# Will this change to a Trainium2 kernel pass its check?

The kernel runs 3 model parts in a row (retnet, hunyuan, clip) on the 8 cores of one Trainium2 chip. It is written with Tile and Bass and kept as a source tree under src/, which a build step joins into one file. The check builds it, runs it in the instruction-level simulator with the race detector on, and compares the outputs with a reference. The source before the change passes.

## The change

~~~diff
--- a/src/common/memory.py
+++ b/src/common/memory.py
@@ -137,7 +137,7 @@
 hunyuan.bup    7
 hunyuan.up     0 1 2 3 4 5
 hunyuan.x2     6 7
-hunyuan.warm   6 7 2 6
+hunyuan.warm   6 7 6 6 7 2
 
 clip.mm        0 1 2
 clip.s         3 4
--- a/src/hunyuan/config.py
+++ b/src/hunyuan/config.py
@@ -26,9 +26,9 @@
 S00 S01 S02 warm3 R0 S10 S11 S12 E00 R1 M200 E01 M210 M201 E02 M211 M202 E10 M212 E11 V00 R2 M300 E12 V01 M310 M301
 E20 M311 V02 M302 E21 M312 V10 V11 R3 E22 V12 X0 E30 V20 E31 V21 E32 V22 V30 V31 V32 X1
 """
-ORDER_OUTPUT = "text kv0 kn0 kv1 kn1 vecs gateo base mix0 warm3 mix1 gain share open o0 o4 o8"
+ORDER_OUTPUT = "text kv0 kn0 kv1 kn1 vecs gateo base warm2 mix0 warm5 mix1 gain share open o0 o4 o8"
 ORDER_CROSS = """
-cq0 bco cq1 cn0 cs0 cq2 cn1 cs1 cq3 cn2 ct0 late cs2 cv0 cn3 ct1 cs3 cv1 ct2 modx land tx0 cv2 ct3
+cq0 bco cq1 cn0 cs0 cq2 cn1 cs1 cq3 cn2 ct0 late cs2 cv0 cn3 ct1 cs3 cv1 ct2 modx land warm2 tx0 cv2 ct3
 modf co0 cv3 tx5 co5 tx8 warm1 co8
 """
 PARTS = {0: 5, 5: 8, 8: KT}
--- a/src/hunyuan/layer.py
+++ b/src/hunyuan/layer.py
@@ -19,7 +19,7 @@
     plan_wqkv, square,
 )
 from src.hunyuan.mod import (
-    mod_finish, mod_matvec, silu_cond, spread_qkv_bias, turn_early_vectors, turn_head_vectors, turn_vectors,
+    Matvec, mod_finish, mod_matvec, silu_cond, spread_qkv_bias, turn_early_vectors, turn_head_vectors, turn_vectors,
 )
 from src.hunyuan.output import o_group, residual_base, share_own_rows, turn_mix
 from src.hunyuan.plan import (
@@ -57,6 +57,14 @@
     part = L.keep("part_" + name, [P, every.shape[2]])
     mod_matvec(L, pieces, cols, part[:])
     block.share(every[:], part[:], name)
+def modulate_first(L, n):
+    if n == 0:
+        L.first_mod = Matvec(L, L.wm01, [slice(t, D, KT) for t in range(KT)])
+    L.first_mod.part(n)
+    if n + 1 == L.first_mod.parts:
+        part = L.keep("part_mod01", [P, L.m01.shape[2]])
+        L.first_mod.total(part[:])
+        L.before.block.share(L.m01[:], part[:], "mod01")
 def finish_first(L, _):
     L.mod01 = L.keep("mod01", [P, 22])
     mod_finish(L, L.m01[:], L.mod01[:], L.b01[:])
@@ -79,7 +87,7 @@
     "w": first_weights, "small": small_loads, "wo": second_weights, "sq": first_square, "store": store_early, "begin": begin, "heads": lambda L, _: head_tiles(L), "tables": begin_norm, "cond": lambda L, _: silu_cond(L),
     "early": lambda L, _: turn_early_vectors(L), "bias": lambda L, _: spread_qkv_bias(L),
     "gains": lambda L, _: turn_head_vectors(L),
-    "mod": lambda L, _: modulate(L, L.wm01, [slice(t, D, KT) for t in range(KT)], L.before.block, L.m01, "mod01"),
+    "mod": modulate_first,
     "finish": finish_first, "mo": ln_moments, "rs": ln_rstd, "apply": ln_apply,
     "turn": turn_tiles, "qkv": qkv_matmul, "norm": qkv_norm, "own": share_own_rows, "index": read_index,
     "modo": lambda L: modulate(L, L.wm2, COLS[0:KT], L.heads_block, L.m2, "mod2"), "qk": qk_turn, "max": early_max,
--- a/src/hunyuan/mod.py
+++ b/src/hunyuan/mod.py
@@ -20,14 +20,26 @@
 def two_parts(L, out, v):
     L.nc.vector.tensor_copy(out[:, :, 0], v)
     L.nc.vector.tensor_tensor(out[:, :, 1], v, out[:, :, 0], ALU.subtract)
+class Matvec:
+    def __init__(self, L, pieces, cols):
+        self.L, self.pieces, self.cols = L, pieces, cols
+        self.ps = L.bank("mod", [P, len(pieces) * len(cols), 2])
+    @property
+    def parts(self):
+        return 2 * len(self.pieces)
+    def part(self, n):
+        (k, i), cols = divmod(n, len(self.pieces)), self.cols
+        height = (128, 48)[k]
+        products(self.L, [(self.ps[:, i * len(cols) + j, :], self.pieces[i][k][:, c], self.L.sil[0:height, k, :], n + j == 0, k == 1)
+                          for j, c in enumerate(cols)])
+    def total(self, out):
+        self.L.nc.vector.tensor_reduce(out, self.ps[:], AXX, ALU.add)
 @scoped
-def mod_matvec(L, pieces, cols, part):
-    n = len(cols)
-    ps = L.bank("mod", [P, len(pieces) * n, 2])
-    for k, height in ((0, 128), (1, 48)):
-        products(L, [(ps[:, i * n + j, :], w[k][:, c], L.sil[0:height, k, :], i + j + k == 0, k == 1)
-                     for i, w in enumerate(pieces) for j, c in enumerate(cols)])
-    L.nc.vector.tensor_reduce(part, ps[:], AXX, ALU.add)
+def mod_matvec(L, pieces, cols, out):
+    matvec = Matvec(L, pieces, cols)
+    for n in range(matvec.parts):
+        matvec.part(n)
+    matvec.total(out)
 def mod_finish(L, every, dst, bias):
     L.nc.vector.tensor_reduce(dst, every.rearrange("p r t -> p t r"), AXX, ALU.add)
     L.nc.vector.tensor_tensor(dst, dst, bias, ALU.add)
--- a/src/schedule.py
+++ b/src/schedule.py
@@ -5,8 +5,8 @@
 from src.hunyuan.plan import modulation_tiles
 from src.retnet import layer as retnet
 BETWEEN = """
-r:x3 h:w0 h:begin0 h:small0 h:sq0 r:D0 r:X5 r:x2 r:x4 r:x5 r:n2 r:U2 h:index h:cond0 r:D1 r:F0 r:t2 r:n3 h:mod0 r:U3 h:wo0 r:D2 r:F1 r:t3 r:n4
-h:mo0 r:U4 h:store0 h:heads0 h:early0 h:bias0 r:D3 h:gains0 r:F2 r:t4 r:n5 h:mo1 r:U5
+r:x3 h:w0 h:begin0 h:small0 h:sq0 r:D0 r:X5 r:x2 r:x4 r:x5 r:n2 r:U2 h:index h:cond0 r:D1 h:mod0 r:F0 r:t2 r:n3 r:U3
+h:mod1 h:wo0 r:D2 h:mod2 r:F1 r:t3 r:n4 h:mod3 h:mo0 r:U4 h:store0 h:heads0 h:early0 h:bias0 r:D3 h:gains0 r:F2 r:t4 r:n5 h:mo1 r:U5
 """
 LAST = """
 h:store1 h:tables0 h:rs0 h:rs1 r:D4 h:apply0 h:apply1 r:t5 h:finish0 r:D5 r:F3 h:turn0 r:F4 h:mo2 h:rs2
~~~

## Review

The change splits the first modulation product into four parts, moves its start earlier, and alters warm-up entries and the bank list of hunyuan.warm. The diff places the warm list in src/common/memory.py near line 140. This look asks how PSUM banks are assigned to names.

~~~text
$ cat -n src/common/memory.py | sed -n '95,174p'
95	retnet.qk      2 1 2 6 1 3
96	retnet.pre     0 5
97	retnet.st      2 7 1 7 5 7 2 4
98	retnet.mix     0 4 5 3 4 1
99	retnet.mixT    5 3 4 6 6 0
100	retnet.o       1 7 5 7 6 7
101	retnet.x1      5 3 2 3 2 7
102	retnet.u       4 5
103	retnet.hidT    1 6 6 6 6 6
104	retnet.d       0 1 2 3
105	retnet.sum     7
106	
107	hunyuan.cond   7
108	hunyuan.mod    7 7 3
109	hunyuan.bqkv   6
110	hunyuan.heads  7
111	hunyuan.vec    6
112	hunyuan.turn   0 1 2
113	hunyuan.qk     3 4
114	hunyuan.v      5 6
115	hunyuan.turnqk 7
116	hunyuan.max    0 1 2 3 4 5 0 1 2 0 1 5
117	hunyuan.half   0 1
118	hunyuan.exp    2 4
119	hunyuan.row    7
120	hunyuan.pv     6
121	hunyuan.text   0 1
122	hunyuan.kv     4 5
123	hunyuan.textk  6
124	hunyuan.xown   1 2
125	hunyuan.mix    3
126	hunyuan.o      0 1 2
127	hunyuan.cq     0 1
128	hunyuan.cqn    2
129	hunyuan.cs     3 4 7 3 0 1 4 7
130	hunyuan.cturn  5
131	hunyuan.cpv    6
132	hunyuan.mix2   2
133	hunyuan.co     0 1 7
134	hunyuan.mean   3
135	hunyuan.var    4
136	hunyuan.gate   5
137	hunyuan.bup    7
138	hunyuan.up     0 1 2 3 4 5
139	hunyuan.x2     6 7
140	hunyuan.warm   6 7 2 6
141	
142	clip.mm        0 1 2
143	clip.s         3 4
144	clip.t         6 7 5
145	"""
146	AREAS = {name: (int(lo), int(size), STAGES.index(a), STAGES.index(b))
147	         for lo, size, name, a, b in (line.split() for line in PLAN.splitlines() if line)}
148	TURNS = {kind: [int(b) for b in banks] for kind, *banks in (line.split() for line in BANKS.splitlines() if line)}
149	def check():
150	    for name, (lo, size, a, b) in AREAS.items():
151	        assert 0 <= lo and lo + size <= END and lo % 32 == 0 and a <= b, name
152	        for other, (lo2, size2, a2, b2) in AREAS.items():
153	            apart = lo + size <= lo2 or lo2 + size2 <= lo or b < a2 or b2 < a
154	            assert other == name or apart, (name, other)
155	    assert all(0 <= b < 8 for banks in TURNS.values() for b in banks)
~~~

The diff uses L.bank, scoped and warm entries. This look asks where in src the warm steps are defined and the bank method is used.

~~~text
$ grep -rnE 'warm|def bank|def scoped|\.bank\(' src
src/retnet/start.py:3:from src.common.products import keep_warm, product, turn
src/retnet/start.py:13:    v, g = ([L.bank(kind, [P, DV]) for _ in FIRST] for kind in "vg")
src/retnet/start.py:14:    qk = [L.bank("qk", [P, 4, P]) for _ in range(2)]
src/retnet/start.py:110:        warm = lambda n: keep_warm(L, self.g[0], L.ones, n)
src/retnet/start.py:111:        warm(WARM[0])
src/retnet/start.py:113:        warm(WARM[1])
src/retnet/start.py:121:                warm(int(i))
src/retnet/start.py:139:        ps = L.bank("pre", [P, NB, P], BF)
src/retnet/project.py:10:            L.qk_ps[b] = L.bank("qk", [P, 4, P])
src/retnet/ffn.py:18:    ps = L.bank("x1", [P, NJ, P], BF)
src/retnet/ffn.py:39:    turn_strided(L, L.bank("hidT", [P, NE, P], BF), L.hid[b], NE, L.hidT[b])
src/retnet/retention.py:7:    L.st_ps[b] = [L.bank("st", [P, 4, P]) for _ in range(b // 4 + 1)]
src/retnet/retention.py:40:    turn_strided(L, L.bank("mixT", [P, NE, P], BF), L.mixg[b], NE, L.mixT[b])
src/hunyuan/cross.py:10:    acc = L.bank("cq", [P, 4, OWN])
src/hunyuan/cross.py:26:    ss = L.bank("cqn", [OWN, 4])
src/hunyuan/cross.py:34:        s = L.bank("cs", [OWN, 2, M_TXT])
src/hunyuan/cross.py:47:    tp = L.bank("cturn", [P, 8, OWN], BF)
src/hunyuan/cross.py:53:    pv, pt = L.bank("cpv", [OWN, 4, E + 1]), L.turned[g]
src/hunyuan/cross.py:60:    tp, m1 = L.bank("mix2", [P, 8, OWN], BF), PARTS[m0]
src/hunyuan/cross.py:67:        L.co_ps = [L.bank("co", [P, 4, OWN]) for _ in range(3)]
src/hunyuan/cross.py:77:    mean = L.bank("mean", [P, OWN])
src/hunyuan/cross.py:86:    var = L.bank("var", [P, OWN])
src/hunyuan/config.py:26:S00 S01 S02 warm3 R0 S10 S11 S12 E00 R1 M200 E01 M210 M201 E02 M211 M202 E10 M212 E11 V00 R2 M300 E12 V01 M310 M301
src/hunyuan/config.py:29:ORDER_OUTPUT = "text kv0 kn0 kv1 kn1 vecs gateo base mix0 warm3 mix1 gain share open o0 o4 o8"
src/hunyuan/config.py:32:modf co0 cv3 tx5 co5 tx8 warm1 co8
src/hunyuan/output.py:14:        tp = L.bank("xown", [P, 8, OWN], BF)
src/hunyuan/output.py:19:    tp = L.bank("mix", [P, KT, HALF], BF)
src/hunyuan/output.py:26:    acc = L.bank("o", [P, 4, OWN])
src/hunyuan/layer.py:87:    "warm": lambda L, n: L.warm(n), "text": text_turn,
src/hunyuan/layer.py:137:    L.warm(1)
src/hunyuan/text.py:15:        tp = L.bank("text", [P, 4, 256], BF)
src/hunyuan/text.py:31:    tq = L.bank("textk", [P, 2, 2, 128], BF)
src/hunyuan/plan.py:4:from src.common.products import keep_warm
src/hunyuan/plan.py:15:    def warm(self, n):
src/hunyuan/plan.py:16:        keep_warm(self, self.bank("warm", [P, 512]), self.ones, n)
src/hunyuan/mod.py:8:    c = L.bank("cond", [P, 2])
src/hunyuan/mod.py:26:    ps = L.bank("mod", [P, len(pieces) * n, 2])
src/hunyuan/mod.py:42:    ps = L.bank("bqkv", [P, 2, 512])
src/hunyuan/attention.py:8:    s, n, q0 = L.bank(kind, [P, 512]), keys.stop - keys.start, 128 * (3 * hf + i)
src/hunyuan/attention.py:12:    u, row, neg = L.units[n], L.bank("row", [P, 384]), L.negb.next()
(76 lines in all)
~~~

plan.py lines 15 and 16 define the warm method over one bank. This look asks what the layer class and its keep method rest on.

~~~text
$ cat -n src/hunyuan/plan.py | sed -n '1,78p'
1	from src.common.arena import Tenant
2	from src.common.machine import Layer
3	from src.common.names import BF, F32, P
4	from src.common.products import keep_warm
5	from src.common.tiles import filled
6	from src.hunyuan.config import D, E, EPS, H, HALF, HT, KT, M_TXT, NT, OWN, SL, T
7	PER_TILE = "st xn acc qn kn kz wqkv squared weights turned"
8	class Hunyuan(Layer):
9	    def __init__(self, m, ins, out):
10	        super().__init__(m, Tenant(m.arena, "hunyuan"), ins, out)
11	        for name in PER_TILE.split():
12	            setattr(self, name, {})
13	    def keep(self, name, shape, dtype=F32):
14	        return self.take("keep", name, shape, dtype)
15	    def warm(self, n):
16	        keep_warm(self, self.bank("warm", [P, 512]), self.ones, n)
17	def modulation_tiles(L):
18	    L.m01, L.m2, L.m345 = (L.keep(f"mall{n}", [P, 8, n]) for n in (22, 11, 33))
19	def constants(L):
20	    L.ones = filled(L.nc.vector, L.keep("ones", [P, 512], BF), 1.0)
21	    L.eps = filled(L.nc.vector, L.keep("eps", [P, 1]), EPS)
22	    L.modT = L.keep("modT", [P, 66])
23	def head_tiles(L):
24	    nc = L.nc
25	    L.qT, L.kT = (L.take("qkv", n, [P, 2, T], BF) for n in ("qT", "kT"))
26	    L.V = L.take("qkv", "V", [P, NT, 2, E + 1], BF)
27	    nc.gpsimd.memset(L.qT[64:128, :, :], 0.0)
28	    nc.gpsimd.memset(L.kT[64:128, :, :], 0.0)
29	    nc.gpsimd.memset(L.kT[96:97, :, :], 1.0)
30	    nc.gpsimd.memset(L.V[:, :, :, E:E + 1], 1.0)
31	def exchanged_tiles(L):
32	    take, ring = (lambda *how: L.take("heads", *how)), (lambda *how: L.mem.ring("heads", *how))
33	    L.Kall = take("Kall", [P, 8, 2, M_TXT], BF)
34	    L.Vall = take("Vall", [P, 8, 2, 2, E + 1], BF)
35	    L.mixg = [take(f"mixg{hf}", [HALF, 8, SL], BF) for hf in range(2)]
36	    L.ztext, L.zntext = ring("ztext", [P, 4, E], F32, 2), ring("zntext", [P, 4, E], BF, 2)
37	    L.xown = take("xown", [OWN, 8, *L.before.slot], L.before.dtype)
38	    L.u = ring("u", [P, 4, OWN], F32, 2)
39	def norm_tiles(L):
40	    L.xh = L.mem.ring("norm", "xh", [P, D], BF, 4)
41	    L.lnst = L.mem.ring("keep", "lnst", [P, 3], F32, 4)
42	    L.triples = filled(L.nc.vector, L.keep("triples", [P, 6 * -(-KT // 2) * 2]), P // 2)
43	def qkv_tiles(L):
44	    L.hT = L.take("hT", "hT", [P, KT, T], BF)
45	    L.z, L.zn = L.mem.ring("z", "z", [P, 4, E], F32, 3), L.mem.ring("z", "zn", [P, 4, E], BF, 4)
46	    L.sq, L.ss = L.mem.ring("keep", "sq", [P, E], BF, 2), L.mem.ring("keep", "ss", [P, 4], F32, 4)
47	def attention_tiles(L):
48	    ring = L.mem.ring
49	    L.pt, L.mix = ring("scores", "pt", [P, NT, 384], BF, 3), ring("scores", "mix", [P, 3, SL], BF, 2)
50	    L.neg, L.negb = ring("keep", "neg", [P, 3, 2], F32, 4), ring("keep", "negb", [P, 3], BF, 4)
51	    L.rec = ring("keep", "rec", [P, 3], F32, 2)
52	    L.units = [{"id": (hf, h), "neg": L.neg.next()} for hf in range(2) for h in range(2)]
53	    for hf in range(2):
54	        L.units[2 * hf]["mix"] = L.units[2 * hf + 1]["mix"] = L.mix.next()
55	def residual_tiles(L):
56	    L.xpT, L.x1T = (L.take("residual", n, [P, KT, OWN]) for n in ("xpT", "x1T"))
57	    L.x1b, L.mixT = (L.take(n, n, [P, KT, OWN], BF) for n in ("x1b", "mixT"))
58	def cross_tiles(L):
59	    L.qc = L.take("own", "qc", [E, H, OWN], BF)
60	    take, ring = (lambda *how: L.take("cross", *how)), (lambda *how: L.mem.ring("cross", *how))
61	    L.p, L.cpt = ring("p", [OWN, 4, M_TXT], BF, 2), ring("cpt", [P, 8, OWN], BF, 2)
62	    L.mix2, L.mix2T = take("mix2", [OWN, H, E], BF), take("mix2T", [P, KT, OWN], BF)
63	    L.q2 = ring("q2", [E, 4, OWN], BF, 2)
64	    L.x2b, L.csq = take("x2b", [P, KT, OWN], BF), take("csq", [P, 2, KT, HALF], BF)
65	    L.cneg, L.crec = (L.mem.ring("keep", n, [OWN, 4], F32, 2) for n in ("cneg", "crec"))
66	    L.rq = L.keep("rq", [OWN, H])
67	def own_tiles(L):
68	    L.rstd = L.take("rstd", "rstd", [P, OWN])
69	    L.cT = L.take("own", "cT", [P, 2, KT, HALF], BF)
70	    L.x2rows = L.take("own", "x2rows", [OWN, D], BF)
71	    L.rall = L.take("own", "rall", [P, 8, OWN])
72	    L.x2tok = L.take("x2tok", "x2tok", [P, NT, SL], BF)
73	    L.cAll = [L.take("gathered", "cAll", [P, 8, KT, HALF], BF) for _ in range(2)]
74	def ffn_tiles(L):
75	    ring = L.mem.ring
76	    L.hid = L.take("hid", "hid", [P, HT, NT, P], BF)
77	    L.part, L.u3 = ring("part", "part", [P, D], BF, 3), ring("up", "u3", [P, 8, HALF], F32, 3)
78	    L.gated, L.o = ring("down", "gated", [P, SL], F32, 2), ring("o", "o", [P, SL], BF, NT)
~~~

The TURNS table is built in memory.py at line 148. This look asks how arena.py takes tiles and banks.

~~~text
$ cat -n src/common/arena.py | sed -n '1,61p'
1	from src.common.memory import AREAS, END, TURNS, check
2	from src.common.names import BF, F32, U16
3	BANK = 2048
4	def width(shape, dtype):
5	    size = 2 if dtype in (BF, U16) else 4
6	    for n in shape[1:]:
7	        size *= n
8	    return -(-size // 32) * 32
9	class Arena:
10	    def __init__(self, tc, stack):
11	        check()
12	        self.sbuf = stack.enter_context(tc.sbuf_pool(name="arena", bufs=1))
13	        self.psum = stack.enter_context(tc.psum_pool(name="banks", bufs=1))
14	        self.serial, self.turns = 0, dict.fromkeys(TURNS, 0)
15	    def area(self, name):
16	        return Area(self, name, *AREAS[name][:2])
17	    def place(self, name, shape, dtype, offset):
18	        self.serial += 1
19	        assert offset + width(shape, dtype) <= END, name
20	        return self.sbuf.tile(shape, dtype, name=f"{name}_{self.serial}", offset=offset)
21	    def bank(self, kind, shape, dtype):
22	        self.serial += 1
23	        turn, self.turns[kind] = self.turns[kind], self.turns[kind] + 1
24	        bank, name = TURNS[kind][turn % len(TURNS[kind])], kind.replace(".", "_")
25	        return self.psum.tile(shape, dtype, name=f"{name}_{self.serial}", offset=BANK * bank)
26	class Area:
27	    def __init__(self, arena, name, start, size):
28	        self.arena, self.name, self.start, self.size = arena, name, start, size
29	        self.taken = 0
30	    def at(self, name, shape, dtype, offset=0):
31	        assert offset + width(shape, dtype) <= self.size, (self.name, name, offset, self.size)
32	        return self.arena.place(name, shape, dtype, self.start + offset)
33	    def take(self, name, shape, dtype):
34	        offset, self.taken = self.taken, self.taken + width(shape, dtype)
35	        return self.at(name, shape, dtype, offset)
36	    def ring(self, name, shape, dtype, n):
37	        offset, size = self.taken, width(shape, dtype)
38	        self.taken += n * size
39	        return Ring(self, name, [offset + k * size for k in range(n)], shape, dtype)
40	class Ring:
41	    def __init__(self, area, name, places, shape, dtype):
42	        self.area, self.name, self.places, self.shape, self.dtype, self.turn = area, name, places, shape, dtype, 0
43	    def next(self, shape=None):
44	        place, self.turn = self.places[self.turn % len(self.places)], self.turn + 1
45	        return self.area.at(self.name, shape or self.shape, self.dtype, place)
46	class Tenant:
47	    def __init__(self, arena, layer):
48	        self.arena, self.layer, self.areas = arena, layer, {}
49	    def area(self, name):
50	        full = name if name in AREAS else f"{self.layer}.{name}"
51	        if full not in self.areas:
52	            self.areas[full] = self.arena.area(full)
53	        return self.areas[full]
54	    def take(self, area, name, shape, dtype=F32):
55	        return self.area(area).take(name, shape, dtype)
56	    def at(self, area, name, shape, dtype=F32, offset=0):
57	        return self.area(area).at(name, shape, dtype, offset)
58	    def ring(self, area, name, shape, dtype, n):
59	        return self.area(area).ring(name, shape, dtype, n)
60	    def bank(self, kind, shape, dtype=F32):
61	        return self.arena.bank(f"{self.layer}.{kind}", shape, dtype)
~~~

The bank table gives retnet.d 0 1 2 3, retnet.sum 7 and hunyuan.mod 7 7 3. The D, F, U, t and n steps of RetNet stand between the parts. This look asks which banks the feed-forward takes.

~~~text
$ cat -n src/retnet/ffn.py | sed -n '1,59p'
1	from src.common.names import ACTF, ALU, AXX, BF, CORES, F32, P
2	from src.common.norms import sum_squares
3	from src.common.products import summed, turn_strided
4	from src.common.tiles import spread
5	from src.retnet.config import CW, D, DV, EARLY, H, NE, NJ, SUM_ON_PE
6	from src.retnet.plan import SUM_ROOM, x1_tile
7	from src.retnet.stats import mean_square, pow_half
8	def out_proj(L, b):
9	    L.o_ps[b] = summed(L, "o", [P, CW], [(L.mr[b][:, h, j, :], L.wo[:, h, j, :]) for h in range(H) for j in range(NE)])
10	def residual(L, b):
11	    nc = L.nc
12	    L.x1b[b], L.x1[b] = L.rings["x1b"].next(), x1_tile(L, b)
13	    for out in (L.x1b[b], L.x1[b]):
14	        nc.vector.tensor_tensor(out=out[:], in0=L.o_ps[b][:], in1=L.xs[:, b, :], op=ALU.add)
15	    L.x1s[b] = L.rings["x1s"].next()
16	    sum_squares(L, L.rings["x1junk"].next()[:], L.x1[b][:], L.x1s[b][:, NJ * P:].bitcast(F32))
17	def send_x1(L, b):
18	    ps = L.bank("x1", [P, NJ, P], BF)
19	    turn_strided(L, ps, L.x1b[b], NJ)
20	    L.nc.vector.tensor_tensor(
21	        out=L.x1s[b][:, 0:NJ * P].bitcast(BF).rearrange("p (j t) -> p j t", t=P), in0=ps[:],
22	        in1=spread(L.gmT, P), op=ALU.mult,
23	    )
24	    (L.mix_block if b in EARLY else L.ffn_block).share(L.x1r[b][:], L.x1s[b][:], f"x1_{b}")
25	def second_rms(L, b):
26	    ss, mse = L.rings["ss2"].next(), L.rings["mse2"].next()
27	    L.nc.vector.reduce_sum(out=ss[:], in_=L.x1r[b][:, :, NJ * P:].bitcast(F32).rearrange("p c o -> p (c o)"), axis=AXX)
28	    mean_square(L, mse[:], ss[:])
29	    L.rs2[b] = L.rings["rs2"].next()
30	    pow_half(L, L.rs2[b][:], mse[:])
31	def up_proj(L, b):
32	    L.u_ps[b] = summed(L, "u", [P, DV], [
33	        (L.x1r[b][:, c, j * P:(j + 1) * P].bitcast(BF), L.wup[:, c, j, :]) for c in range(CORES) for j in range(NJ)])
34	def gelu(L, b):
35	    L.hid[b] = L.rings["hid"].next()
36	    L.nc.scalar.activation(L.hid[b][:], L.u_ps[b][:], ACTF.Gelu_apprx_tanh, scale=L.rs2[b][:])
37	def turn_hid(L, b):
38	    L.hidT[b] = L.rings["hidT"].next()
39	    turn_strided(L, L.bank("hidT", [P, NE, P], BF), L.hid[b], NE, L.hidT[b])
40	def down_proj(L, b):
41	    part = L.rings["part"].next()
42	    for n in range(0, D, 512):
43	        ps = summed(L, "d", [P, 512], [(L.hidT[b][:, j, :], L.wdn[j][:, n:n + 512]) for j in range(NE)])
44	        L.nc.scalar.copy(part[:, n:n + 512], ps[:])
45	    L.ffn_block.send(L.recv[b][:], part[:], f"part{b}", rearrange="R p (S n) -> S p R n", sizes={"n": CW})
46	def finish(L, b):
47	    add, recv = L.nc.vector.tensor_tensor, L.recv[b]
48	    if b in SUM_ON_PE:
49	        total = summed(L, "sum", [P, CW], [(L.ident[:], recv[:, c, :]) for c in range(CORES)])[:]
50	    else:
51	        t = L.at("xts", f"sum{b}", [P, 4, CW], F32, SUM_ROOM)
52	        add(out=t[:], in0=recv[:, 0:4, :], in1=recv[:, 4:8, :], op=ALU.add)
53	        add(out=t[:, 0:2, :], in0=t[:, 0:2, :], in1=t[:, 2:4, :], op=ALU.add)
54	        add(out=t[:, 0, :], in0=t[:, 0, :], in1=t[:, 1, :], op=ALU.add)
55	        total = t[:, 0, :]
56	    y = L.y[:, b]
57	    add(out=y[:, 0:CW].bitcast(BF), in0=total, in1=L.x1[b][:], op=ALU.add)
58	    L.handover.add_moments(y, L.rings["y_stats"].next()[:])
59	    L.handover.send(b, y, f"rows{b}")
~~~

Arena.bank advances one turn per call; with the order lines and layer.py 137 the new warm turns are 6, 7, 6, 6, 7, 2, so the cross warm1 takes bank 7, which hunyuan.co also lists. This look asks how co_ps and cpv live in cross.py.

~~~text
$ cat -n src/hunyuan/cross.py | sed -n '1,80p'
1	from src.common.names import ACTF, ALU, BF, P
2	from src.common.norms import centred, feature_sum, rsqrt_act
3	from src.common.order import scoped
4	from src.common.products import product, products, turn, turn_blocks
5	from src.common.softmax import exponents, negated_max, weighted_means
6	from src.common.tiles import rows, spread
7	from src.hunyuan.config import D, E, HALF, KT, M_TXT, OWN, PARTS
8	@scoped
9	def cq_group(L, g):
10	    acc = L.bank("cq", [P, 4, OWN])
11	    split = 8 if g == 0 else KT
12	    sums = []
13	    for k0, k1 in ((0, split), (split, KT)):
14	        for i in range(4):
15	            c0 = E * (4 * g + i)
16	            m = min(128, D - c0)
17	            for kt in range(k0, k1):
18	                sums.append((acc[0:m, i, :], L.wcq.row(kt)[:, c0:c0 + m], L.x1b[:, kt, :], i == 0 and kt == 0, kt == KT - 1))
19	    products(L, sums)
20	    hs = slice(4 * g, 4 * g + 4)
21	    L.nc.vector.tensor_tensor(L.qc[0:E, hs, :], acc[0:E, :, :], spread(L.heads["b_cq"][:, hs], OWN), ALU.add)
22	    L.squared[g] = L.q2.next()
23	    L.nc.scalar.activation(L.squared[g][:], L.qc[0:E, hs, :], ACTF.Square)
24	@scoped
25	def cq_norm(L, g):
26	    ss = L.bank("cqn", [OWN, 4])
27	    for i in range(4):
28	        product(L, ss[:, i:i + 1], [(L.squared[g][:, i, :], L.ones[0:E, 0:1])])
29	    rsqrt_act(L, L.rq[:, 4 * g:4 * g + 4], ss[:], 1.0 / E, L.eps[0:OWN])
30	@scoped
31	def cross_scores(L, g):
32	    neg, sc = L.cneg.next(), []
33	    for i in range(0, 4, 2):
34	        s = L.bank("cs", [OWN, 2, M_TXT])
35	        for k in range(2):
36	            h = 4 * g + i + k
37	            product(L, s[:, k, :], [(L.qc[0:E, h, :], L.Kall[0:E, h // 2, h % 2, :])])
38	        negated_max(L, neg[:, i:i + 2], s[:])
39	        sc.append(s)
40	    L.nc.vector.tensor_tensor(neg[:], neg[:], L.rq[:, 4 * g:4 * g + 4], ALU.mult)
41	    p = L.weights[g] = L.p.next()
42	    for i in range(4):
43	        h = 4 * g + i
44	        exponents(L, p[:, i, :], sc[i // 2][:, i % 2, :], bias=neg[:, i:i + 1], scale=L.rq[:, h:h + 1])
45	@scoped
46	def cross_turn(L, g):
47	    tp = L.bank("cturn", [P, 8, OWN], BF)
48	    turn(L, [(tp[:, 2 * i + k, :], L.weights[g][:, i, 128 * k:128 * k + 128]) for i in range(4) for k in range(2)])
49	    L.turned[g] = L.cpt.next()
50	    L.nc.vector.tensor_copy(L.turned[g][:], tp[:])
51	@scoped
52	def cross_values(L, g):
53	    pv, pt = L.bank("cpv", [OWN, 4, E + 1]), L.turned[g]
54	    for i in range(4):
55	        h = 4 * g + i
56	        product(L, pv[:, i, :], [(pt[:, 2 * i + k, :], L.Vall[:, h // 2, k, h % 2, :]) for k in range(2)])
57	    weighted_means(L, L.mix2[:, 4 * g:4 * g + 4, :], pv, L.crec.next()[:], E)
58	@scoped
59	def turn_mix2(L, m0):
60	    tp, m1 = L.bank("mix2", [P, 8, OWN], BF), PARTS[m0]
61	    turn_blocks(L, tp, rows(L.mix2[:]), range(m0, m1))
62	    L.nc.vector.tensor_copy(L.mix2T[:, m0:m1, :], tp[:, 0:m1 - m0, :])
63	@scoped
64	def co_part(L, k0):
65	    k1 = PARTS[k0]
66	    if k0 == 0:
67	        L.co_ps = [L.bank("co", [P, 4, OWN]) for _ in range(3)]
68	    for g in range(0, KT, 4):
69	        n, acc = min(4, KT - g), L.co_ps[g // 4]
70	        products(L, [(acc[:, mm, :], L.wco.row(kt)[:, 128 * (g + mm):128 * (g + mm) + 128], L.mix2T[:, kt, :],
71	                      mm == 0 and kt == 0, kt == KT - 1) for mm in range(n) for kt in range(k0, k1)])
72	        if k1 == KT:
73	            L.nc.vector.tensor_tensor(L.x2T[:, g:g + n, :], acc[:, 0:n, :], L.x1T[:, g:g + n, :], ALU.add)
74	            L.nc.scalar.copy(L.x2b[:, g:g + n, :], L.x2T[:, g:g + n, :])
75	@scoped
76	def centre(L):
77	    mean = L.bank("mean", [P, OWN])
78	    feature_sum(L, mean[:], L.ones, [L.x2b[:, m, :] for m in range(KT)])
79	    for hf in range(2):
80	        ts = slice(HALF * hf, HALF * hf + HALF)
~~~

retnet.sum sits in bank 7 and finish uses it for b in SUM_ON_PE. This look asks whether F0 or F1, now between mod0 and mod3 on bank 7, are in it.

~~~text
$ grep -rnE 'SUM_ON_PE|SUM_ROOM|DOWN_ON|CHUNKS' src
src/retnet/config.py:44:SUM_ON_PE = (4, 5)
src/retnet/plan.py:17:SUM_ROOM = 3 * XT_ROOM
src/retnet/ffn.py:5:from src.retnet.config import CW, D, DV, EARLY, H, NE, NJ, SUM_ON_PE
src/retnet/ffn.py:6:from src.retnet.plan import SUM_ROOM, x1_tile
src/retnet/ffn.py:48:    if b in SUM_ON_PE:
src/retnet/ffn.py:51:        t = L.at("xts", f"sum{b}", [P, 4, CW], F32, SUM_ROOM)
src/clip/config.py:41:CHUNKS = (
src/clip/config.py:46:RUNS = tuple(s for ch in CHUNKS for s in ch.subs)
src/clip/output.py:4:from src.clip.config import BLK, CHUNKS, DIES, DIM, RUNS
src/clip/output.py:27:    if ch is CHUNKS[-1]:
src/clip/output.py:29:        L.stream.hold([L.t[n] for n in names] + [L.t[f"y_{c.name}"] for c in CHUNKS[:-1]])
src/clip/output.py:32:        engine = nc.scalar if ch is not CHUNKS[0] and b % 2 else nc.sync
src/clip/layer.py:5:from src.clip.config import CHUNKS, GROUP, LAYERS
src/clip/layer.py:74:    return [*ahead, *((ch.name, chunk_strand(L, ch), 0) for ch in CHUNKS), ("v", spread_vectors(L), 9)]
src/clip/start.py:9:from src.clip.config import BLK, CHUNKS, DIES, DIM, EPS, GROUP, HD, MASKED, MT
src/clip/start.py:56:    for ch in CHUNKS:
src/clip/start.py:67:            free = [("normed", CHUNKS[0].name)] if ch is CHUNKS[-1] else []
src/clip/start.py:69:            if tt == CHUNKS[-1].tiles[-1]:
src/clip/start.py:80:        on_act = ch is CHUNKS[0] or m % 2 == 1
src/clip/project.py:6:from src.clip.config import CHUNKS, GROUP, HD, K4_COPY, MT, Q4, QKV, grouped, tile_groups
src/clip/project.py:19:    return [("attended", l, ch.name) for ch in CHUNKS] if l >= 0 else []
src/clip/project.py:37:        if ch is CHUNKS[0]:
src/clip/exchanges.py:5:from src.clip.config import CHUNKS, LAYERS, RUNS
src/clip/exchanges.py:12:    kinds = [(kind, ch.name) for kind in ("h", "part", "out") for ch in CHUNKS]
src/clip/exchanges.py:13:    kinds += [(kind, l, ch.name) for kind in "kv" for l in range(LAYERS) for ch in CHUNKS]
src/clip/exchanges.py:15:    for ch in CHUNKS:
src/clip/plan.py:6:from src.clip.config import CHUNKS, DIES, DIM, GROUP, HD, LAYERS, MT, QKV, RUNS, VECTORS
src/clip/plan.py:34:        for ch in CHUNKS:
src/clip/plan.py:50:    for ch in CHUNKS:
src/clip/plan.py:65:    for ch in CHUNKS:
src/clip/plan.py:71:    for ch in CHUNKS:
src/clip/attention.py:7:from src.clip.config import CHUNKS, GROUP, HD, MASKED, PAIRS, QK_SCALE, slots_of
src/clip/attention.py:10:    return [(c, r) for c in CHUNKS for r in c.subs if r.row0 <= s.row0]
src/clip/attention.py:44:    arrivals = [("k", l, c.name) for c in CHUNKS[:ch.index + 1]]
src/clip/attention.py:93:               needs=[("pt", l, ch.name, pair)] + [("v", l, c.name) for c in CHUNKS[:ch.index + 1]])
src/clip/loads.py:7:from src.clip.config import CHUNKS, FT, HD, LAYERS, MT, QKV, TABLE_ROWS, VECTORS
src/clip/loads.py:46:    return [(f"used_{name}", l, ch.name) for ch in CHUNKS] if l >= 0 else []
src/clip/loads.py:72:                    needs = [(e, ch.name) for e in ("residual", "normed") for ch in CHUNKS] + [("stored", NT - 1)]
~~~

Two hazards need the rule for a tile placed at a taken address: bank 7 under co_ps and bank 7 under the modulation sum. This look asks which library lines hold that rule for fixed offsets, release and deadlock.

~~~text
$ grep -rnE 'offset.*(overlap|live|release|evict)|(overlap|release).*offset|[Dd]eadlock' docs
(library or docs, not printed)
~~~

SUM_ON_PE is (4, 5), so F0 and F1 take no bank 7. In cross.py co_ps is taken at line 67 and still used by co8, after warm1 on bank 7. The docs search pointed to 02-tile.md lines 48 to 62; this look asks what Tile does with an old tile used after its bytes were retaken.

~~~text
$ cat -n docs/trainium-docs/programming-models/02-tile.md | sed -n '40,72p'
(library or docs, not printed)
~~~

The warm turns and the warm1 place between tx8 and co8 rest on the order strings. This look asks for the complete strings and the values of KT and PARTS that decide what lies in the third co bank.

~~~text
$ cat -n src/hunyuan/config.py | sed -n '1,34p'
1	from src.common.names import ALL_AXES, P
2	T, D, H, E = 768, 1408, 16, 88
3	KT = D // P
4	NT = T // P
5	M_TXT, D_TXT = 256, 1024
6	HID = 6144 // 8
7	HT = HID // P
8	SL = D // 8
9	OWN = T // 8
10	HALF = OWN // 2
11	SCALE = 0.106600358
12	EPS = 1e-6
13	def input_shard_spec():
14	    cols, rows, vec = (None, ALL_AXES), (ALL_AXES, None), (ALL_AXES,)
15	    return {
16	        "cond": cols, "w_mod": rows,
17	        "w_q": cols, "w_k": cols, "w_v": cols, "b_q": vec, "b_k": vec, "b_v": vec,
18	        "w_ck": cols, "w_cv": cols, "b_ck": vec, "b_cv": vec,
19	        "w_up": cols, "b_up": vec, "w_down": rows,
20	    }
21	ORDER_QKV = """
22	qk0 apply2 apply3 norm1 turn2 mo4 rs4 qkv2 apply4 qk1 mo5 rs5 norm2 qkv3 apply5 turn4 qk2 norm3
23	qkv4 norm4 own qkv5 qk3 norm5 max1 qk4 qk5 modo
24	"""
25	ORDER_HEADS = """
26	S00 S01 S02 warm3 R0 S10 S11 S12 E00 R1 M200 E01 M210 M201 E02 M211 M202 E10 M212 E11 V00 R2 M300 E12 V01 M310 M301
27	E20 M311 V02 M302 E21 M312 V10 V11 R3 E22 V12 X0 E30 V20 E31 V21 E32 V22 V30 V31 V32 X1
28	"""
29	ORDER_OUTPUT = "text kv0 kn0 kv1 kn1 vecs gateo base mix0 warm3 mix1 gain share open o0 o4 o8"
30	ORDER_CROSS = """
31	cq0 bco cq1 cn0 cs0 cq2 cn1 cs1 cq3 cn2 ct0 late cs2 cv0 cn3 ct1 cs3 cv1 ct2 modx land tx0 cv2 ct3
32	modf co0 cv3 tx5 co5 tx8 warm1 co8
33	"""
34	PARTS = {0: 5, 5: 8, 8: KT}
~~~

The third co bank is 7 and warm1 is written there before co8. Page 02-tile.md says of tiles placed by offset that the first write to one waits for the last use of any tile that held those bytes before. Warm1's first write thus waits for co8 on the third co bank, and could move behind it only if the scheduler may reorder. This look asks whether src fixes the order.

~~~text
$ grep -rnE 'manual_schedule|TileContext|tile_context|schedul|psum_pool|priority' src
src/main.py:2:from src import schedule
src/main.py:16:        stack.enter_context(tc.manual_schedule())
src/main.py:22:        schedule.first_layer(R, H)
src/main.py:23:        schedule.second_layer(R, H, C)
src/main.py:24:        schedule.third_layer(H, C)
src/common/arena.py:13:        self.psum = stack.enter_context(tc.psum_pool(name="banks", bufs=1))
~~~

Line 206 of the same page concerned an order that cannot run. This look asks under which scheduling mode an instruction behind which the freeing use stands on the same engine stops the compile.

~~~text
$ cat -n docs/trainium-docs/programming-models/02-tile.md | sed -n '184,222p'
(library or docs, not printed)
~~~

main.py line 16 puts the kernel under manual_schedule without an engine list, and page 02-tile.md says every engine then keeps its written order and a slot freed only later on the same engine stops the compile. That settles the bank 7 hazard.

## Verdict

1. The change splits mod01 into four parts between RetNet steps, adds warm steps and rewrites the hunyuan.warm banks.
2. Mod accumulator, bank 7, now open from mod0 to mod3: F0 and F1 are not in SUM_ON_PE = (4, 5), D takes banks 0 to 3, U 4 and 5, t2 and t3 bank 6. bias0 and gains0 follow mod3. Start and stop flags match the old loop. No conflict found.
3. Warm turns: arena.py lines 23 and 24 advance one entry per call. The calls are heads warm3 = 6, output warm2 = 7, warm5 = 6, cross warm2 = 6, warm1 = 7, layer.py line 137 = 2. Before, the cross warm1 was the third call, bank 2.
4. hunyuan.co is 0 1 7. cross.py line 67 takes the three banks at co0; KT is 11, so co8 still writes and reads the third, bank 7. warm1 stands between tx8 and co8.
5. The first warm1 matmul must wait for the last use of that tile, in co8. co8's matmuls stand behind it on the tensor engine, and main.py line 16 fixes the written order. This weighs most: a cycle, likely refused by the build as a deadlock.

Forecast: deadlock.

## The check

~~~text
tile_stack_retnet_hunyuan_clip_b.py: 50 modules, 3137 lines
E   concourse.bass_interp.DeadlockException: Deadlock detected!
E   Tile hunyuan_warm_681_4155 (needed by I-4156, InstMatmult from src/common/products.py:27) is waiting for a slot of tag 'offset=14336 bytes=2048 bufs=1 align_bytes=32' of pool 'banks' (bufs=1); all of that tag's slots are held by hunyuan_co_676_4040.
E   If the tiles on a line above must be live at the same time, raise bufs= for their tag or give some of them another tag.
E   If tiles on the same bytes must be live at the same time, give one of them other bytes, for example with offset= or a larger ring window.
Core 0 deadlocked waiting for tile slot hunyuan_warm_681_4155 (space=PSUM, bytes=262144, tag=Some("offset=14336 bytes=2048 bufs=1 align_bytes=32_banks_98")) in I-4156
(cores stuck: [0]; every core's waits and its program are in check.log)
1 failed
~~~

## Finding the cause

The build stops where hunyuan_warm_681 at offset 14336 waits for hunyuan_co_676, the third co bank. Before a patch, this look asks whether the textk tile, bank 6, may still be read after warm5, which also takes bank 6.

~~~text
$ cat -n src/hunyuan/text.py | sed -n '1,37p'
1	from src.common.names import ACTF, ALU, BF, P
2	from src.common.order import scoped
3	from src.common.products import summed, turn
4	from src.hunyuan.config import E, M_TXT, SL
5	from src.hunyuan.qkv import rms_heads
6	def text_tiles(L):
7	    L.kc = L.keep("kc", [P, 2, M_TXT], BF)
8	    L.vc = L.keep("vc", [P, 2, 2, E + 1], BF)
9	    L.nc.gpsimd.memset(L.vc[:, :, :, E:E + 1], 1.0)
10	    L.nc.gpsimd.memset(L.kc[64:128, :, :], 0.0)
11	@scoped
12	def text_turn(L):
13	    L.memT = L.at("text", "memT", [P, 8, M_TXT], BF, 4096)
14	    for g in range(2):
15	        tp = L.bank("text", [P, 4, 256], BF)
16	        turn(L, [(tp[:, kk, 128 * i:128 * i + 128], L.memx[:, i, 4 * g + kk::8]) for kk in range(4) for i in range(2)])
17	        L.nc.vector.tensor_copy(L.memT[:, 4 * g:4 * g + 4, :], tp[:])
18	@scoped
19	def text_kv(L, i):
20	    kv = summed(L, "kv", [P, 2, SL], [(L.memT[:, kt, 128 * i:128 * i + 128], L.wckv[:, :, kt, :]) for kt in range(8)])
21	    z = L.ztext.next()
22	    bias = L.bckv[:].rearrange("p (a e) -> p a e", e=E)
23	    L.nc.vector.tensor_tensor(z[:], kv[:].rearrange("p a (h e) -> p (a h) e", e=E), bias, ALU.add)
24	    L.nc.gpsimd.tensor_copy(L.vc[:, i, :, 0:E], z[:, 2:4, :])
25	    L.kz[i] = z
26	@scoped
27	def text_norm(L, i):
28	    L.kn[i] = rms_heads(L, L.kz[i][:, 0:2, :], L.zntext.next()[:, 0:2, :])
29	@scoped
30	def text_gain(L):
31	    tq = L.bank("textk", [P, 2, 2, 128], BF)
32	    turn(L, [(tq[0:E, h, i, :], L.kn[i][:, h, :]) for i in range(2) for h in range(2)])
33	    kc = L.kc[0:E, :, :].rearrange("p h (i k) -> p h i k", i=2)
34	    L.nc.scalar.activation(kc, tq[0:E, :, :, :], ACTF.Copy, scale=L.gk[:, 1:2])
35	def text_share(L):
36	    L.heads_block.share(L.Kall[0:E], L.kc[0:E], "keys", sent="sent_keys")
37	    L.heads_block.share(L.Vall[:], L.vc[:], "values", sent="sent_values")
~~~

The output order places warm2 after base and warm5 between mix0 and mix1. This look asks which banks base, mix and o keep open across those warm steps.

~~~text
$ cat -n src/hunyuan/output.py | sed -n '1,33p'
1	from src.common.handover import group_of
2	from src.common.names import ALU, BF, P
3	from src.common.order import scoped
4	from src.common.products import product, turn, turn_strided
5	from src.common.tiles import rows, spread
6	from src.hunyuan.config import HALF, KT, OWN
7	def share_own_rows(L):
8	    L.heads_block.send(L.xown[:], L.y[:], "xown", rearrange="R (S j) t f -> S (t j) R f", sizes={"j": 16, "t": 6})
9	@scoped
10	def residual_base(L):
11	    L.gb = L.keep("gb", [P, KT])
12	    L.nc.vector.tensor_tensor(L.gb[:], L.modT[:, 0:KT], L.vec["b_o"], ALU.mult)
13	    for m0, m1 in ((0, 6), (6, KT)):
14	        tp = L.bank("xown", [P, 8, OWN], BF)
15	        turn(L, [(tp[:, m - m0, :], group_of(L.xown, m, L.before.per)) for m in range(m0, m1)])
16	        L.nc.vector.tensor_tensor(L.xpT[:, m0:m1, :], tp[:, 0:m1 - m0, :], spread(L.gb[:, m0:m1], OWN), ALU.add)
17	@scoped
18	def turn_mix(L, hf):
19	    tp = L.bank("mix", [P, KT, HALF], BF)
20	    turn_strided(L, tp, rows(L.mixg[hf][:]), KT)
21	    copy = L.nc.scalar.copy if hf == 0 else L.nc.vector.tensor_copy
22	    copy(L.mixT[:, :, HALF * hf:HALF * hf + HALF], tp[:])
23	@scoped
24	def o_group(L, g):
25	    nc, n = L.nc, min(4, KT - g)
26	    acc = L.bank("o", [P, 4, OWN])
27	    for mm in range(n):
28	        cols = slice(128 * (g + mm), 128 * (g + mm) + 128)
29	        product(L, acc[:, mm, :], [(L.wo.row(kt)[:, cols], L.mixT[:, kt, :]) for kt in range(KT)])
30	    u = L.u.next()
31	    nc.vector.tensor_tensor(u[:, 0:n, :], acc[:, 0:n, :], spread(L.modT[:, g:g + n], OWN), ALU.mult)
32	    nc.vector.tensor_tensor(L.x1T[:, g:g + n, :], u[:, 0:n, :], L.xpT[:, g:g + n, :], ALU.add)
33	    nc.scalar.copy(L.x1b[:, g:g + n, :], L.x1T[:, g:g + n, :])
~~~

The cross warm2 takes bank 6, which cpv also takes, and hunyuan.vec is bank 6. This look asks how the vector Stack holds its bank.

~~~text
$ cat -n src/common/vectors.py | sed -n '1,29p'
1	from src.common.names import BF, F32
2	from src.common.products import product, turn
3	from src.common.stream import Load
4	class Stack:
5	    def __init__(self, L, area, name, rows, width=128):
6	        self.L, self.rows, self.names, self.used = L, L.take(area, name + "_rows", [rows, width], BF), {}, 0
7	        self.name, self.n, self.width = name, rows, width
8	    def load(self, name, src, rows, at=None, cols=slice(None), queue="bulk"):
9	        at = self.used if at is None else at
10	        self.names[name], self.used = (at, rows), max(self.used, at + rows)
11	        return Load(self.rows[at:at + rows, cols], src, queue, self.rows)
12	    def turn(self, kind, area="keep", dtype=F32):
13	        return self.columns_of(self.turn_rows(kind), area, dtype)
14	    def turn_rows(self, kind):
15	        ps = self.L.bank(kind, [128, -(-self.n // 32) * 32], BF)
16	        turn(self.L, [(ps[0:self.width, 0:self.n], self.rows[:])])
17	        return ps
18	    def columns_of(self, ps, area, dtype=F32):
19	        L = self.L
20	        self.cols = L.take(area, self.name, [self.width, self.n], dtype)
21	        L.nc.vector.tensor_copy(self.cols[:], ps[0:self.width, 0:self.n])
22	        return self.cols
23	    def __getitem__(self, name):
24	        at, n = self.names[name]
25	        return self.cols[:, at:at + n]
26	def columns(L, out, row, one, step):
27	    for j in range(step):
28	        last = product(L, out[:, j:j + 1], [(row[:, j::step], one)])
29	    return last
~~~

The last warm call stands before up_first. This look asks which banks the feed-forward steps hold open at that call, to choose its bank.

~~~text
$ cat -n src/hunyuan/ffn.py | sed -n '1,60p'
1	import concourse.bass as bass
2	from src.common.names import ACTF, ALU, AXX, BF, P
3	from src.common.order import scoped
4	from src.common.products import product, products, summed, turn
5	from src.common.tiles import rows, spread
6	from src.hunyuan.config import D, HALF, HT, KT, OWN, SL
7	from src.hunyuan.mod import two_parts
8	def split_shift(L):
9	    L.s3 = L.keep("s3", [P, KT, 2], BF)
10	    two_parts(L, L.s3, L.modT[:, KT:2 * KT])
11	@scoped
12	def prepare_up(L):
13	    nc, s3 = L.nc, L.s3
14	    bps, L.bup = L.bank("bup", [P, HT, 2]), L.keep("bup", [P, HT])
15	    for kt in range(KT):
16	        w = L.wup.row(kt)
17	        products(L, [(bps[:, ht, :], w[:, 128 * ht:128 * ht + 128], s3[:, kt, :], ht == 0 and kt == 0, kt == KT - 1)
18	                     for ht in range(HT)])
19	        nc.vector.tensor_scalar(L.wup.row(kt), L.wup.row(kt), L.modT[:, 2 * KT + kt:2 * KT + kt + 1], None, ALU.mult)
20	    nc.vector.tensor_reduce(L.bup[:], bps[:], AXX, ALU.add)
21	    nc.vector.tensor_tensor(L.bup[:], L.bup[:], L.vec["b_up"], ALU.add)
22	GATE_TILES = 3
23	def own_features(L, engine):
24	    core = L.m.index(engine)
25	    return core * KT // 8 - core // 7, (core * KT % 8) * (SL // KT) + core // 7 * 128
26	def split_gate(L):
27	    L.m5 = L.keep("m5", [P, GATE_TILES, 2], BF)
28	    first, _ = own_features(L, L.nc.vector)
29	    two_parts(L, L.m5, L.modT[:, bass.ds(first + 3 * KT, GATE_TILES)])
30	@scoped
31	def own_gate(L):
32	    ps = L.bank("gate", [P, 4, 128])
33	    for i in range(GATE_TILES):
34	        product(L, ps[:, i, :], [(L.m5[:, i, j:j + 1].to_broadcast([P, 128]), L.ident[:]) for j in range(2)])
35	    L.gsl, (_, at) = L.keep("gsl", [P, SL]), own_features(L, L.nc.scalar)
36	    L.nc.scalar.copy(L.gsl[:], rows(ps[:])[:, bass.ds(at, SL)])
37	@scoped
38	def residual_rows(L):
39	    gb = L.keep("gb5", [P, KT])
40	    L.nc.vector.tensor_tensor(gb[:], L.modT[:, 3 * KT:4 * KT], L.vec["b_down"], ALU.mult)
41	    xb = L.take("xb", "xb", [P, KT, OWN], BF)
42	    L.nc.vector.tensor_tensor(xb[:], L.x2T[:], spread(gb[:], OWN), ALU.add)
43	    for m0, m1 in ((0, 6), (6, KT)):
44	        tp = L.bank("x2", [P, 8, 128], BF)
45	        turn(L, [(tp[0:OWN, m - m0, :], xb[:, m, :]) for m in range(m0, m1)])
46	        L.nc.scalar.copy(L.x2rows[:, 128 * m0:128 * m1], rows(tp[0:OWN, 0:m1 - m0, :]))
47	    L.cross_block.send(L.x2tok[:], L.x2rows[:], "x2tok", rearrange="R (t j) (S n) -> S (R j) t n", sizes={"j": 16, "n": SL})
48	def _up_term(L, hf, ht, kt):
49	    return L.wup.row(kt)[:, 128 * ht:128 * ht + 128], L.cAll[hf][:, :, kt, :]
50	def _up_finish(L, up, hf, ht):
51	    u = L.u3.next()
52	    L.nc.vector.tensor_tensor(u[:], up[:], L.rall[:, :, HALF * hf:HALF * hf + HALF], ALU.mult)
53	    dst = L.hid[:, ht, 3 * hf:3 * hf + 3, :].rearrange("p i (r j) -> p r i j", r=8)
54	    L.nc.scalar.activation(dst, u[:].rearrange("p r (i j) -> p r i j", j=16), ACTF.Gelu_apprx_tanh, bias=L.bup[:, ht:ht + 1])
55	@scoped
56	def up_first(L, meanwhile):
57	    ups = [L.bank("up", [P, 8, HALF]) for _ in range(HT)]
58	    for kt in range(KT):
59	        for ht in range(HT):
60	            product(L, ups[ht][:], [_up_term(L, 0, ht, kt)], opens=kt == 0, closes=kt == KT - 1)
~~~

Those lines show no bank that output holds open over its warm steps: gain takes textk after warm5, the xown and mix tiles are read out in their own steps. Stack.turn copies at once, and prepare_up drains bup. The question for this run is whether returning the cross warm1 to bank 2 and the last warm call to bank 6 clears the build.

The message names hunyuan_warm_681 at offset 14336, which is bank 7 of 2048 bytes, held by hunyuan_co_676. cross.py line 67 takes hunyuan.co banks 0, 1 and 7 at co0, and co8 still accumulates into the third. ORDER_CROSS puts warm1 between tx8 and co8. Each warm call advances one entry of the list in memory.py, so with one warm2 added to ORDER_OUTPUT and one to ORDER_CROSS, warm1 is the fifth call and reads the fifth entry of "6 7 6 6 7 2", bank 7. Its matmul waits for the last use of the co tile, while co8 stands behind it on the tensor engine under manual_schedule. Before the change the third entry gave warm1 bank 2. The changed hunyuan.warm line set it off.

~~~diff
--- a/src/common/memory.py
+++ b/src/common/memory.py
@@ -137,7 +137,7 @@
 hunyuan.bup    7
 hunyuan.up     0 1 2 3 4 5
 hunyuan.x2     6 7
-hunyuan.warm   6 7 6 6 7 2
+hunyuan.warm   6 7 6 6 2 6
 
 clip.mm        0 1 2
 clip.s         3 4
~~~

The build likely passes the cross layer, because bank 2 holds the mix2 tile, whose copy after tx8 does not depend on co8. The last warm call returns to its former bank 6. The mod accumulator on bank 7 conflicts with nothing that was read, so the check likely passes.

~~~text
tile_stack_retnet_hunyuan_clip_b.py: 50 modules, 3137 lines
Relative error of output 0 in the simulator: 4.580e-03
Relative error of output 1 in the simulator: 5.369e-03
Relative error of output 2 in the simulator: 6.714e-03
1 passed
~~~

## Why

The build stopped with hunyuan_warm_681 waiting for the bytes at offset 14336, bank 7, held by hunyuan_co_676. In src/hunyuan/cross.py, co_part takes banks 0, 1 and 7 at co0, and co8 still accumulates into and reads the third. ORDER_CROSS writes warm1 before co8, and src/main.py enters manual_schedule, so the warm matmul waited for a tile whose remaining matmuls stood behind it on the tensor engine. Warm1 is the fifth warm call of the changed kernel, and the fifth entry of "6 7 6 6 7 2" is 7. With the last two entries set to 2 and 6, the check passed; the runs do not separate these entries, but the message names a co tile.

In these runs, warm1 between co0 and co8 failed on bank 7, which hunyuan.co held, and passed on bank 2, before the change and in the last version.

Read before the verdict: src/common/memory.py:95-174, src/hunyuan/plan.py:1-78, src/common/arena.py:1-61, src/retnet/ffn.py:1-59, src/hunyuan/cross.py:1-80, docs/trainium-docs/programming-models/02-tile.md:40-72, src/hunyuan/config.py:1-34, docs/trainium-docs/programming-models/02-tile.md:184-222.
